# Will this change to a Trainium2 kernel pass its check?

The kernel runs 3 model parts in a row (tinystar, lstm, stablelm) on the 8 cores of one Trainium2 chip. It is written with Tile and Bass and kept as a source tree under src/, which a build step joins into one file. The check builds it, runs it in the instruction-level simulator with the race detector on, and compares the outputs with a reference. The source before the change passes.

## The change

~~~diff
--- a/src/common/norm.py
+++ b/src/common/norm.py
@@ -1,15 +1,21 @@
 from src.common.types import ALU, F32, P
 STATS, MOMENTS = 6, 2
-def normalize(core, out, x, width, eps, tag, chunk=384):
-    arena, nc = core.arena, core.nc
-    n = width // chunk
-    stats = arena.tile("small", [P, n, STATS], F32, at=0, name=f"{tag}_stats")
-    for i in range(n):
-        nc.vector.bn_stats(stats[:, i, :], x[:, i * chunk : (i + 1) * chunk])
-    moments = arena.tile("small", [P, MOMENTS], F32, at=128, name=f"{tag}_moments")
-    nc.vector.bn_aggr(moments[:], stats[:])
-    rstd = arena.tile("small", [P, 1], F32, at=160, name=f"{tag}_rstd")
-    nc.gpsimd.tensor_scalar(rstd[:], moments[:, 1:2], eps, None, ALU.add)
-    nc.gpsimd.tensor_tensor(rstd[:], rstd[:], core.half[:], ALU.pow)
-    nc.vector.tensor_scalar(out, x, moments[:, 0:1], rstd[:], ALU.subtract, ALU.mult)
+class Stats:
+    def __init__(self, core, x, width, tag, chunk=384):
+        self.core, self.x, self.chunk, self.tag, self.taken = core, x, chunk, tag, 0
+        self.tile = core.arena.tile("small", [P, width // chunk, STATS], F32, at=0, name=f"{tag}_stats")
+    def take(self):
+        i = self.taken
+        self.core.nc.vector.bn_stats(self.tile[:, i, :], self.x[:, i * self.chunk : (i + 1) * self.chunk])
+        self.taken += 1
+    def normalize(self, out, eps):
+        core, nc, arena = self.core, self.core.nc, self.core.arena
+        while self.taken < self.tile.shape[1]:
+            self.take()
+        moments = arena.tile("small", [P, MOMENTS], F32, at=128, name=f"{self.tag}_moments")
+        nc.vector.bn_aggr(moments[:], self.tile[:])
+        rstd = arena.tile("small", [P, 1], F32, at=160, name=f"{self.tag}_rstd")
+        nc.gpsimd.tensor_scalar(rstd[:], moments[:, 1:2], eps, None, ALU.add)
+        nc.gpsimd.tensor_tensor(rstd[:], rstd[:], core.half[:], ALU.pow)
+        nc.vector.tensor_scalar(out, self.x, moments[:, 0:1], rstd[:], ALU.subtract, ALU.mult)
 
--- a/src/common/vectors.py
+++ b/src/common/vectors.py
@@ -14,7 +14,7 @@
         view = self.rows[:].rearrange("n (p k) -> n k p", k=self.blocks)
         for k in range(self.blocks):
             core.nc.tensor.transpose(bank[:, k, :], view[:, k, :], core.consts.eye[0:n, 0:n])
-        core.nc.vector.tensor_copy(self.tile[:], bank[:])
+        core.nc.scalar.copy(self.tile[:], bank[:])
     def at(self, name, i, j):
         row = self.first[name] + i
         return self.tile[:, j, row : row + 1]
--- a/src/lstm/plan.py
+++ b/src/lstm/plan.py
@@ -5,6 +5,7 @@
     ("step", 3456),
     ("y1_mine", 2048),
     ("y1", 4096),
+    ("y0", 1536),
     ("y0t", 1408),
 ]
 WEIGHTS = {"w_in": 46080, "w_back": 54272, "lstm_o": 62464}
--- a/src/schedule.py
+++ b/src/schedule.py
@@ -36,17 +36,20 @@
             ])
         keys = Keys(core, "turn_keys")
         def idle(norm):
-            if norm == "m0":
+            if norm == "a0":
+                core.gains.turn("total")
+            elif norm == "m0":
                 first.extend(lstm_state.turn_state(core, *late[0], keys.role, "narrow"))
                 first.append(lstm_weights.turn_gate_biases(core, "up"))
+                core.stable_gains.turn("queries")
+                core.warm(4, "total")
             elif norm == "a1":
-                core.stable_gains.turn("total")
                 keys.turn_groups(1, "SS")
+                core.warm(3, "up_in")
             elif norm == "m1":
                 keys.turn_groups(1, "SS")
-        x, lstm_input = tinystar.run(core, x, load_rest, idle)
-        y0 = handover.round_output(core, x)
-        lstm_input.send_first(y0)
+                core.warm(5, "total")
+        y0, lstm_input = tinystar.run(core, x, load_rest, idle)
         keys.role = "late"
         core.nc.scalar.preload_act_table(ACT.Exp)
         core.stream.run_ahead(30)
--- a/src/stablelm/plan.py
+++ b/src/stablelm/plan.py
@@ -1,6 +1,5 @@
 FIXED = [("stable_gains_rows", 2048)]
 WORK = [
-    ("y0", 1536),
     ("values", 8192),
     ("sx", 2048),
     ("query_blocks", 2048),
--- a/src/stablelm/project.py
+++ b/src/stablelm/project.py
@@ -1,5 +1,5 @@
 from src.common.matmul import accumulate
-from src.common.norm import normalize
+from src.common.norm import Stats
 from src.common.types import ACT, ALU, BF16, F32, P, X
 from src.stablelm.config import BLOCKS, EPS, HEAD, HEADS, MINE, ROTARY, SEQS, UNIQUE
 def take_rows(core, rows):
@@ -10,7 +10,7 @@
     return x
 def normed(core, x):
     xn = core.arena.tile("sxn", [P, UNIQUE], BF16, name="sxn")
-    normalize(core, xn[:], x[:], UNIQUE, EPS, "s", chunk=512)
+    Stats(core, x[:], UNIQUE, "s", chunk=512).normalize(xn[:], EPS)
     return xn
 def turned(core, xn):
     arena, nc = core.arena, core.nc
--- a/src/tinystar/ffn.py
+++ b/src/tinystar/ffn.py
@@ -1,6 +1,6 @@
 from src.common.exchange import PairExchange
 from src.common.matmul import accumulate
-from src.common.types import ACT, ALU, BF16, F32, P
+from src.common.types import ACT, BF16, F32, P
 from src.tinystar.config import HIDDEN, KT, TOKENS, WIDTH
 from src.tinystar.output import HALVES
 from src.tinystar.weights import CHUNKS
@@ -8,8 +8,9 @@
 PER_BANK = 3
 def open_exchange(core, i):
     h = core.arena.tile("h_in", [P, KT, TOKENS], BF16, name=f"h_in{i}")
-    sums = core.arena.tile("partial_in", [P, WIDTH], F32, name=f"partial_in{i}")
-    return PairExchange(core, [h[:], sums[:]]), h, sums
+    sums = [core.arena.tile("sums_in", [P, WIDTH // 2], BF16, at=WIDTH * n, name=f"sums_in{i}{n}") for n in range(2)]
+    outs = [h, *sums]
+    return PairExchange(core, [out[:] for out in outs]), outs
 def up(core, i, h, weights, hid, role):
     nc = core.nc
     for group in range(BLOCKS // PER_BANK):
@@ -21,32 +22,35 @@
         for j in blocks:
             bias = core.gains.at("b_up", CHUNKS * i + j // KT, j % KT)
             nc.scalar.activation(hid[:, j, :], bank[:, j % PER_BANK, :], ACT.Gelu_apprx_tanh, bias=bias)
-def down(core, i, weights, hid, role, half, bias=False):
-    lo, hi = HALVES[half]
+def down(core, i, weights, hid, role, half, first=None, between=None):
+    nc, (lo, hi) = core.nc, HALVES[half]
     bank = core.arena.bank(role, [P, WIDTH // 2], F32, turn=half, name=f"{role}{i}_bank{half}")
     pairs = [(hid[:, k, :], weights[k // KT][:, k % KT, lo:hi]) for k in range(BLOCKS)]
-    if bias:
-        pairs.insert(0, (core.consts.ones[0:1, 0:TOKENS], core.rows.at("b_down", WIDTH * i + lo, hi - lo)))
-    accumulate(core.nc, bank[:], pairs)
+    if first:
+        pairs.insert(0, first)
+    accumulate(nc, bank[:], pairs[: BLOCKS // 2], stop=False)
+    if between:
+        between()
+    accumulate(nc, bank[:], pairs[BLOCKS // 2 :], start=False, stop=first is None)
     return bank
-def feed_forward(core, i, x, h, exchange, h_in, sums_in):
+def feed_forward(core, i, h, exchange, outs, finish, between=None):
     arena, nc = core.arena, core.nc
     core.stream.open(f"h{i}", exchange.send(h[:], 0))
     own, other = (arena.tile("hid", [P, BLOCKS, TOKENS], BF16, at=3072 * n, name=f"hid{i}{n}") for n in range(2))
     ups = [core.stream.get(f"up{i}{j}", ahead=0) for j in range(CHUNKS)]
     downs = [core.stream.get(f"down{i}{j}", ahead=0) for j in range(CHUNKS)]
-    core.stream.run_ahead(4)
+    core.stream.run_ahead(8)
     up(core, i, h, ups, own, "up")
-    up(core, i, h_in, ups, other, "up_in")
-    partial = arena.tile("partial", [P, WIDTH], F32, name=f"partial{i}")
+    up(core, i, outs[0], ups, other, "up_in")
     for half, copy in enumerate((nc.vector.tensor_copy, nc.scalar.copy)):
-        lo, hi = HALVES[half]
-        copy(partial[:, lo:hi], down(core, i, downs, other, "down_in", half)[:])
-    core.stream.open(f"sums{i}", exchange.send(partial[:], 1))
-    banks = [down(core, i, downs, own, "down", half, bias=True) for half in range(2)]
-    core.stream.run_ahead(4)
+        partial = arena.tile("partial", [P, WIDTH // 2], BF16, at=WIDTH * half, name=f"partial{i}{half}")
+        copy(partial[:], down(core, i, downs, other, "down_in", half)[:])
+        marks = exchange.send(partial[:], 1 + half)
+    core.stream.open(f"sums{i}", marks)
+    core.stream.run_ahead(8)
     for half, (lo, hi) in enumerate(HALVES):
-        nc.vector.tensor_tensor(x[:, lo:hi], x[:, lo:hi], banks[half][:], ALU.add)
-        if half == 0:
-            nc.vector.tensor_tensor(x[:], x[:], sums_in[:], ALU.add)
+        bias = core.consts.ones[0:1, 0:TOKENS], core.rows.at("b_down", WIDTH * i + lo, hi - lo)
+        bank = down(core, i, downs, own, "down", half, bias, between if half else None)
+        nc.tensor.matmul(bank[:], core.consts.eye[:], outs[1 + half][:], start=False, stop=True)
+        finish(half, bank)
 
--- a/src/tinystar/handover.py
+++ b/src/tinystar/handover.py
@@ -1,12 +1,29 @@
 from src.common.exchange import Exchange, store_on_first
-from src.common.types import BF16, P
+from src.common.types import ALU, BF16, P
 from src.tinystar.config import KT, TOKENS, WIDTH
+from src.tinystar.output import HALVES
 FIRST, STEP = 32, 12
 PARTS = [(0, 2), *((t, t + 1) for t in range(2, 8))]
-def round_output(core, x):
-    y0 = core.arena.tile("y0", [P, WIDTH], BF16, name="y0")
-    core.nc.vector.tensor_copy(y0[:], x[:])
-    return y0
+class End:
+    def __init__(self, core, x):
+        self.core, self.x = core, x
+        self.y0 = core.arena.tile("y0", [P, WIDTH], BF16, name="y0")
+        self.bank = None
+    def finish(self, half, bank):
+        lo, hi = HALVES[half]
+        self.core.nc.vector.tensor_tensor(self.y0[:, lo:hi], self.x[:, lo:hi], bank[:], ALU.add)
+        if half:
+            self.turn(range(KT // 2, KT))
+    def turn_first(self):
+        self.bank = self.core.arena.bank("narrow", [P, KT, TOKENS], BF16, turn=0, name="y0t_bank")
+        self.turn(range(KT // 2))
+    def turn(self, blocks):
+        for k in blocks:
+            self.core.nc.tensor.transpose(self.bank[:, k, :], self.y0[:, k * P : (k + 1) * P], self.core.consts.eye[:])
+    def send(self):
+        lstm_input = Input(self.core)
+        lstm_input.send_first(self.bank)
+        return self.y0, lstm_input
 class Input:
     def __init__(self, core):
         self.core, self.tiles, self.packed, at = core, [], [], 0
@@ -17,11 +34,8 @@
         self.exchange = Exchange(core, [self.out(0)])
     def out(self, part):
         return self.tiles[part][:].rearrange("p r k m -> p r (k m)")
-    def send_first(self, y0):
-        arena, nc, at = self.core.arena, self.core.nc, 0
-        bank = arena.bank("narrow", [P, KT, TOKENS], BF16, turn=0, name="y0t_bank")
-        for k in range(KT):
-            nc.tensor.transpose(bank[:, k, :], y0[:, k * P : (k + 1) * P], self.core.consts.eye[:])
+    def send_first(self, bank):
+        arena, nc = self.core.arena, self.core.nc
         lo, hi = FIRST, FIRST + STEP * PARTS[0][1]
         first = arena.tile("y0t", [P, KT, hi - lo], BF16, at=0, name="y0t_first")
         nc.vector.tensor_copy(first[:], bank[:, :, lo:hi])
--- a/src/tinystar/layer.py
+++ b/src/tinystar/layer.py
@@ -1,12 +1,14 @@
+from functools import partial
 from concourse import bass
-from src.common.types import BF16, F32, P
+from src.common.norm import Stats
+from src.common.types import ALU, BF16, F32, P
 from src.common.exchange import Exchange
 from src.tinystar.attend import Attention
 from src.tinystar.config import HEAD, HEADS, LAYERS, TOKENS, WIDTH
-from src.tinystar.handover import Input
+from src.tinystar.handover import End
 from src.tinystar.project import keys_and_values, normed, queries
 from src.tinystar.ffn import feed_forward, open_exchange
-from src.tinystar.output import attention_output
+from src.tinystar.output import HALVES, attention_output
 def load_tokens(core, ins):
     raw = core.arena.tile("x_first", [P, WIDTH], BF16, name="x_first")
     rows = ins["tinystar_x"].rearrange("(m c) d -> c m d", c=8)
@@ -26,17 +28,18 @@
 def run(core, x, load_rest, idle):
     raw, x = x, core.arena.tile("x", [P, WIDTH], F32, name="x")
     core.warm(26, "wide")
+    stats = Stats(core, raw[:], WIDTH, "a0")
     for i in range(LAYERS):
         every = core.arena.tile("kv_all", [P, 8, 2 * HEAD], BF16, name=f"kv_all{i}")
         exchange = Exchange(core, [every[:]])
-        before = None if i else lambda: core.gains.turn("total")
-        h = normed(core, x if i else raw, i, "g_a", "b_a", f"a{i}", before)
+        h = normed(core, stats, i, "g_a", "b_a", lambda: idle(f"a{i}"))
         if i == 0:
             core.nc.scalar.copy(x[:], raw[:])
             qt, kt = padded(core)
         keys_and_values(core, i, h, every, exchange)
-        exchange, h_in, sums_in = open_exchange(core, i)
-        core.warm(3, "turn_keys")
+        exchange, outs = open_exchange(core, i)
+        if i == 0:
+            core.warm(3, "turn_keys")
         queries(core, i, h, qt)
         attention = Attention(core, i, qt, kt)
         if i == 0:
@@ -45,12 +48,17 @@
             load_rest()
         attention.take(every)
         mix = attention.run()
-        attention_output(core, i, x, mix)
-        idle(f"m{i}")
-        h = normed(core, x, i, "g_m", "b_m", f"m{i}")
-        feed_forward(core, i, x, h, exchange, h_in, sums_in)
-        if i == LAYERS - 1:
-            lstm_input = Input(core)
-        idle(f"a{i + 1}")
-    return x, lstm_input
+        stats = Stats(core, x[:], WIDTH, f"m{i}")
+        attention_output(core, i, x, mix, stats)
+        h = normed(core, stats, i, "g_m", "b_m", lambda: idle(f"m{i}"))
+        if i < LAYERS - 1:
+            stats = Stats(core, x[:], WIDTH, f"a{i + 1}")
+            feed_forward(core, i, h, exchange, outs, partial(add, core, x, stats))
+    end = End(core, x)
+    feed_forward(core, i, h, exchange, outs, end.finish, end.turn_first)
+    return end.send()
+def add(core, x, stats, half, bank):
+    lo, hi = HALVES[half]
+    core.nc.vector.tensor_tensor(x[:, lo:hi], x[:, lo:hi], bank[:], ALU.add)
+    stats.take()
 
--- a/src/tinystar/output.py
+++ b/src/tinystar/output.py
@@ -2,12 +2,14 @@
 from src.common.types import ALU, F32, P
 from src.tinystar.config import PAIRS, TOKENS, WIDTH
 HALVES = columns(WIDTH, WIDTH // 2)
-def attention_output(core, i, x, mix):
+def attention_output(core, i, x, mix, stats):
     w, nc = core.stream.get(f"o{i}"), core.nc
-    core.warm(4, "total")
-    for turn, (lo, hi) in enumerate(HALVES):
-        bank = core.arena.bank("queries", [P, WIDTH // 2], F32, turn=turn, name=f"o{i}_bank{turn}")
-        pairs = [(mix[:, k, :], w[:, k, lo:hi]) for k in range(PAIRS)]
-        accumulate(nc, bank[:], pairs + [(core.consts.ones[0:1, 0:TOKENS], core.rows.at("b_o", WIDTH * i + lo, hi - lo))])
+    banks = [core.arena.bank("queries", [P, WIDTH // 2], F32, turn=n, name=f"o{i}_bank{n}") for n in range(2)]
+    for bank, (lo, hi) in zip(banks, HALVES):
+        nc.tensor.matmul(bank[:], core.consts.ones[0:1, 0:TOKENS], core.rows.at("b_o", WIDTH * i + lo, hi - lo), start=True, stop=False)
+    core.warm(3, "total")
+    for bank, (lo, hi) in zip(banks, HALVES):
+        accumulate(nc, bank[:], [(mix[:, k, :], w[:, k, lo:hi]) for k in range(PAIRS)], start=False)
         nc.vector.tensor_tensor(x[:, lo:hi], x[:, lo:hi], bank[:], ALU.add)
+        stats.take()
 
--- a/src/tinystar/plan.py
+++ b/src/tinystar/plan.py
@@ -13,7 +13,7 @@
     ("rows", 9728),
     ("wkv", 1536),
 ]
-IN_RING = [("h_in", 1536), ("partial", 3072), ("partial_in", 3072)]
+IN_RING = [("h_in", 1536), ("partial", 1536), ("sums_in", 1536)]
 SHARED = {"const_raw": "hid", "kv": "mixed", "x_first": "mix", "gains_rows": "x"}
 BANKS = {
     "wide": (0, 2, 2),
--- a/src/tinystar/project.py
+++ b/src/tinystar/project.py
@@ -1,16 +1,12 @@
 from src.common.matmul import accumulate
-from src.common.norm import normalize
 from src.common.transpose import turn_blocks
 from src.common.types import BF16, F32, P
 from src.tinystar.config import BLOCK_TOKENS, EPS, HEAD, KT, PAIRS, TOKENS, WIDTH
-def normed(core, x, i, gain, bias, tag, before=None):
-    arena = core.arena
+def normed(core, stats, i, gain, bias, before):
+    arena, tag = core.arena, stats.tag
     xn = arena.tile("xn", [P, WIDTH], BF16, name=f"{tag}_xn")
-    normalize(core, xn[:], x[:], WIDTH, EPS, tag)
-    if before:
-        before()
-    else:
-        core.warm(7, "total")
+    stats.normalize(xn[:], EPS)
+    before()
     h = arena.tile("h", [P, KT, TOKENS], BF16, name=f"{tag}_h")
     view = xn[:].rearrange("t (p k) -> t k p", k=KT)
     column = lambda name: lambda k: core.gains.at(name, i, k)
~~~

## Review

The change moves y0 between plans, halves the partial tiles, splits the pair exchange into three sends and reshapes norm statistics. Which files make up src, so that the arena, exchange and stream code can be opened?

~~~text
$ wc -l src/*
    1 src/NAME
  206 src/build.py
   24 src/common/arena.py
   47 src/common/consts.py
   24 src/common/core.py
   73 src/common/exchange.py
    7 src/common/matmul.py
   14 src/common/norm.py
    4 src/common/order.py
   21 src/common/pipe.py
   37 src/common/plan.py
    2 src/common/ring.py
   57 src/common/stream.py
   21 src/common/transpose.py
    9 src/common/types.py
   33 src/common/vectors.py
   41 src/late.py
   24 src/loads.py
    5 src/lstm/config.py
   51 src/lstm/layer.py
   37 src/lstm/output.py
   11 src/lstm/plan.py
   26 src/lstm/state.py
   47 src/lstm/step.py
   34 src/lstm/weights.py
   22 src/main.py
   55 src/schedule.py
   30 src/stablelm/cache.py
   12 src/stablelm/config.py
   61 src/stablelm/layer.py
   44 src/stablelm/mix.py
   20 src/stablelm/output.py
   38 src/stablelm/plan.py
   69 src/stablelm/project.py
   40 src/stablelm/scores.py
   52 src/stablelm/softmax.py
   23 src/stablelm/weights.py
  115 src/tinystar/attend.py
   14 src/tinystar/config.py
   51 src/tinystar/ffn.py
   46 src/tinystar/handover.py
   55 src/tinystar/layer.py
   12 src/tinystar/output.py
   28 src/tinystar/plan.py
   45 src/tinystar/project.py
   26 src/tinystar/weights.py
 1714 total
~~~

The listing gives 46 files, with placement likely decided in src/common/arena.py and src/common/plan.py. How does the arena place a tile given its plan, and what do at and turn mean there?

~~~text
$ cat -n src/common/arena.py | sed -n '1,24p'
1	from src.common.plan import BANKS, BANK_BYTES, SPOTS
2	class Arena:
3	    def __init__(self, stack, tc):
4	        self.tc = tc
5	        self.sbuf = stack.enter_context(tc.sbuf_pool(name="arena", bufs=1))
6	        self.psum = stack.enter_context(tc.psum_pool(name="banks", bufs=1))
7	        self.count = 0
8	    def tile(self, spot, shape, dtype, at=0, name=None):
9	        first, size = SPOTS[spot]
10	        need = _free_bytes(shape, dtype)
11	        assert at + need <= size, f"{spot}: {at} + {need} bytes do not fit in {size}"
12	        self.count += 1
13	        return self.sbuf.tile(shape, dtype, name=name or f"{spot}_{self.count}", offset=first + at)
14	    def bank(self, role, shape, dtype, turn=0, name=None):
15	        first, width, slots = BANKS[role]
16	        assert _free_bytes(shape, dtype) <= width * BANK_BYTES, f"{role}: {shape} does not fit in {width} banks"
17	        self.count += 1
18	        bank = first + width * (turn % slots)
19	        return self.psum.tile(shape, dtype, name=name or f"{role}_{self.count}", offset=bank * BANK_BYTES)
20	def _free_bytes(shape, dtype):
21	    size = 4 if "32" in str(dtype) else 2
22	    for n in shape[1:]:
23	        size *= n
24	    return size
~~~

The listing gave src/common/plan.py 37 lines. How are the regions of FIXED, WORK, IN_RING and SHARED turned into byte offsets, and are there asserts on size?

~~~text
$ cat -n src/common/plan.py | sed -n '1,37p'
1	from src.common.ring import SLOT, SLOTS
2	from src.lstm import plan as lstm
3	from src.stablelm import plan as stablelm
4	from src.tinystar import plan as tinystar
5	SBUF_BYTES = 192 * 1024
6	BANK_BYTES = 2048
7	SPOTS = {}
8	BANKS = tinystar.BANKS | lstm.BANKS | stablelm.BANKS
9	def lay(first, table, limit=SBUF_BYTES):
10	    for name, size in table:
11	        assert name not in SPOTS and first % 32 == 0, name
12	        SPOTS[name] = (first, size)
13	        first += size
14	    assert first <= limit, f"{table[-1][0]} ends at {first}, {first - limit} bytes too far"
15	    return first
16	RING = lay(0, [
17	    ("fixed", 32),
18	    ("consts", 2688),
19	    ("gains", 384),
20	    ("stable_gains", 128),
21	    ("angles", 32),
22	    ("rows_late", 2560),
23	    ("small", 1024),
24	    *lstm.FIXED,
25	    *stablelm.FIXED,
26	])
27	KEYS = lay(RING, [("ring", SLOT * (SLOTS + 1))])
28	WORK = lay(KEYS, [("keys", 65536)])
29	lay(RING + SLOT * SLOTS, tinystar.IN_RING, KEYS)
30	lay(WORK, tinystar.WORK)
31	lay(WORK, lstm.WORK + stablelm.WORK)
32	GAP = RING + stablelm.GAP
33	lay(GAP, stablelm.EARLY, GAP + stablelm.GAP_BYTES)
34	lay(GAP, stablelm.LATE, GAP + stablelm.GAP_BYTES)
35	for table in (tinystar.SHARED, stablelm.SHARED):
36	    for spot, owner in table.items():
37	        SPOTS[spot] = SPOTS[owner]
~~~

The listing gave src/common/exchange.py 73 lines. How does PairExchange allocate semaphores and counts per output, and does it accept three outputs instead of two?

~~~text
$ cat -n src/common/exchange.py | sed -n '1,73p'
1	from concourse import mybir
2	from concourse.libnrt import ArmIdentity, PhysicalAddress, logical_to_physical_core_id
3	from concourse.replica_groups import get_dma_mask_from_physical
4	from src.common.types import CORES, GROUP
5	def route(arm, to):
6	    phys = logical_to_physical_core_id(arm.logical - arm.logical % CORES + to, arm.node_id_4)
7	    target = PhysicalAddress.from_phys(phys, arm.node_id_4)
8	    return target.pnc, target.rid, get_dma_mask_from_physical(arm.pa.phys, target.phys)
9	def arriving_on_first():
10	    sums = {}
11	    for k in range(128):
12	        _, _, mask = route(arm := ArmIdentity(k, n=128), 0)
13	        sums.setdefault(arm.logical - arm.logical % CORES, []).append(bin(mask).count("1"))
14	    (total,) = {sum(counts) for counts in sums.values()}
15	    return total
16	def arriving_from_partner():
17	    arms = [ArmIdentity(k, n=128) for k in range(128)]
18	    (count,) = {bin(route(arm, arm.logical % CORES ^ 1)[2]).count("1") for arm in arms}
19	    return count
20	class Exchange:
21	    def __init__(self, core, outs=(), firsts=(), stream=None):
22	        self.core, self.outs, self.firsts, self.left = core, list(outs), list(firsts), len(outs) + len(firsts)
23	        self.local_inc = core.nc.gpsimd.remote_dma_broadcast_local_sem_inc
24	        ties = {} if outs else dict(alternate_barrier_sems=True)
25	        shared = [*self.outs, *(out for out, _ in self.firsts)]
26	        stream = stream if outs else "first"
27	        self.manager = core.tc.collective(replica_groups=GROUP, shared_outs=shared, sems=2 * self.left, stream=stream, **ties)
28	        self.collective = self.manager.__enter__()
29	    def _sent(self):
30	        self.left -= 1
31	        if not self.left:
32	            self.manager.__exit__(None, None, None)
33	    def send(self, mine, pattern, sizes=None, part=0):
34	        cc, out = self.collective, self.outs[part]
35	        recv, local = cc.sems[2 * part : 2 * part + 2]
36	        inc = cc.remote_dma_broadcast_einops(out, mine, remote_sem=recv, repeat=pattern, sizes=sizes, local_sem=local)
37	        sent = cc.wait_inc(local, self.local_inc, acquire_for_writing=[mine])
38	        arrived = cc.wait_inc(recv, inc, acquire=[out])
39	        self._sent()
40	        return sent, arrived
41	    def send_to_first(self, parts):
42	        cc = self.collective
43	        for arm in self.core.tc.SwitchCoreId([mybir.EngineType.Pool], n=128):
44	            rank = arm.logical % CORES
45	            pid, routing_id, mask = route(arm, 0)
46	            for n, mine in parts.items():
47	                recv, local = cc.sems[2 * (len(self.outs) + n) : 2 * (len(self.outs) + n) + 2]
48	                at = dict(pid=pid, routing_id=routing_id, dma_engine_mask=mask)
49	                cc.remote_dma(self.firsts[n][1](rank), mine, remote_sem=recv, local_sem=local, **at)
50	                cc.wait_inc(local, bin(mask).count("1"), acquire_for_writing=[mine])
51	                if rank == 0:
52	                    cc.wait_inc(recv, arriving_on_first(), acquire=[self.firsts[n][0]])
53	        for _ in parts:
54	            self._sent()
55	class PairExchange:
56	    def __init__(self, core, outs):
57	        self.core, self.outs, self.left = core, list(outs), len(outs)
58	        self.manager = core.tc.collective(replica_groups=GROUP, shared_outs=self.outs, sems=2 * self.left, stream="first", alternate_barrier_sems=True)
59	        self.collective = self.manager.__enter__()
60	    def send(self, mine, part):
61	        cc = self.collective
62	        recv, local = cc.sems[2 * part : 2 * part + 2]
63	        for arm in self.core.tc.SwitchCoreId([mybir.EngineType.Pool], n=128):
64	            pid, routing_id, mask = route(arm, arm.logical % CORES ^ 1)
65	            cc.remote_dma(self.outs[part], mine, remote_sem=recv, local_sem=local, pid=pid, routing_id=routing_id, dma_engine_mask=mask)
66	        sent = cc.wait_inc(local, arriving_from_partner(), acquire_for_writing=[mine])
67	        arrived = cc.wait_inc(recv, arriving_from_partner(), acquire=[self.outs[part]])
68	        self.left -= 1
69	        if not self.left:
70	            self.manager.__exit__(None, None, None)
71	        return sent, arrived
72	def store_on_first(core, engine, out, source):
73	    engine.dma_start(out=out, in_=source, cond=core.pid < 1)
~~~

The listing gave src/common/stream.py 57 lines. What do open, get and run_ahead do?

~~~text
$ cat -n src/common/stream.py | sed -n '1,57p'
1	from src.common.order import wait_for
2	from src.common.ring import SLOT, SLOTS
3	from src.common.types import BF16
4	SEMAPHORES = 12
5	IN_FLIGHT = 4
6	RUN = 4608
7	class Load:
8	    def __init__(self, name, shape, parts, spot=None, at=0, run=RUN):
9	        self.name, self.shape, self.parts, self.spot, self.at, self.run = name, shape, parts, spot, at, run
10	class Gate:
11	    def __init__(self, name):
12	        self.name = name
13	class Stream:
14	    def __init__(self, core, items):
15	        self.core, self.items, self.next, self.slot, self.count = core, list(items), 0, 0, 0
16	        self.landed = [core.tc.alloc_semaphore(f"landed{i}") for i in range(SEMAPHORES)]
17	        self.tiles, self.marks, self.gate, self.sections = {}, {}, None, []
18	    def open(self, name, marks=(None, None)):
19	        self.marks[name], self.marks[name + "+"] = marks
20	    def start(self, name):
21	        while name not in self.tiles:
22	            self._step()
23	    def run_ahead(self, count):
24	        for _ in range(count):
25	            if self.next == len(self.items) or (isinstance(self.items[self.next], Gate) and self.items[self.next].name not in self.marks):
26	                return
27	            self._step()
28	    def get(self, name, ahead=4):
29	        self.start(name)
30	        self.run_ahead(ahead)
31	        return self.tiles[name]
32	    def _step(self):
33	        item, core = self.items[self.next], self.core
34	        self.next += 1
35	        if isinstance(item, Gate):
36	            self.gate = self.marks[item.name] or self.gate
37	            return
38	        if item.spot is None:
39	            spot, at = "ring", self.slot % SLOTS * SLOT
40	            self.slot += 1
41	        else:
42	            spot, at = item.spot, item.at
43	        tile = core.arena.tile(spot, item.shape, BF16, at=at, name=f"w_{item.name}")
44	        landed = self.landed[self.count % SEMAPHORES]
45	        self.count += 1
46	        done = {(landed, 16 * len(item.parts)): [tile[:]]}
47	        with core.tc.tile_critical(name=f"load_{item.name}", done=done) as section:
48	            for pick, source in item.parts:
49	                core.nc.sync.dma_start(out=pick(tile), in_=source, max_dma_last_dim=item.run).then_inc(landed, 16)
50	        if self.gate is not None:
51	            wait_for(core.tc, section, self.gate.ins.name, "bulk loads wait for the exchange")
52	        self.sections.append(section)
53	        if len(self.sections) > IN_FLIGHT:
54	            wait_for(core.tc, section, self.sections[-1 - IN_FLIGHT].name, "an exchange queues behind loads in flight")
55	        self.tiles[item.name] = tile
56	def whole(tile):
57	    return tile[:]
~~~

Arena tiles sit at SPOTS offset plus at, with a size assert; PairExchange takes two semaphores per part; a Gate blocks run_ahead until marked. The hazards are h_in, partial and sums_in laid one after another in the ring tail, y0 overlapping tinystar spots, and bank sharing through narrow and queries. What do the tinystar tables place where?

~~~text
$ cat -n src/tinystar/plan.py | sed -n '1,28p'
1	WORK = [
2	    ("kt", 4096),
3	    ("vo", 2048),
4	    ("qt", 3072),
5	    ("x", 3072),
6	    ("xn", 1536),
7	    ("h", 1536),
8	    ("kv_all", 2048),
9	    ("pt", 3072),
10	    ("mix", 1536),
11	    ("mixed", 768),
12	    ("hid", 6144),
13	    ("rows", 9728),
14	    ("wkv", 1536),
15	]
16	IN_RING = [("h_in", 1536), ("partial", 3072), ("partial_in", 3072)]
17	SHARED = {"const_raw": "hid", "kv": "mixed", "x_first": "mix", "gains_rows": "x"}
18	BANKS = {
19	    "wide": (0, 2, 2),
20	    "queries": (0, 1, 2),
21	    "turn_keys": (2, 1, 2),
22	    "narrow": (4, 1, 3),
23	    "total": (7, 1, 1),
24	    "up": (4, 1, 4),
25	    "up_in": (0, 1, 4),
26	    "down_in": (4, 1, 2),
27	    "down": (6, 1, 2),
28	}
~~~

WORK puts x at 9216 to 12288 (4096+2048+3072, then 3072 bytes); narrow starts at bank 4 like down_in and up. End allocates y0 before the last feed_forward while x, hid and rows are still used. Which lstm table receives y0, and at which offset does it lie?

~~~text
$ cat -n src/lstm/plan.py | sed -n '1,11p'
1	FIXED = [("state", 3072), ("cell", 768), ("state_mine", 384), ("h0", 2048), ("c0", 256), ("lstm_b_o", 256), ("gate_bias", 32)]
2	WORK = [
3	    ("xt", 9216),
4	    ("x_mine", 1536),
5	    ("step", 3456),
6	    ("y1_mine", 2048),
7	    ("y1", 4096),
8	    ("y0t", 1408),
9	]
10	WEIGHTS = {"w_in": 46080, "w_back": 54272, "lstm_o": 62464}
11	BANKS = {"gates": (0, 1, 3), "rows": (3, 1, 1)}
~~~

In lstm order y0 now spans 20352 to 21888 (9216+1536+3456+2048+4096, plus 1536) and y0t 21888 to 23296, with values still at 23296. That crosses pt, mix, mixed and hid. run_ahead grows from 4 to 8 in feed_forward. In which order do the gates and the loads stand in the stream items?

~~~text
$ cat -n src/loads.py | sed -n '1,24p'
1	from src.common.stream import Gate
2	from src.lstm import weights as lstm
3	from src.stablelm import cache
4	from src.stablelm import weights as stablelm
5	from src.tinystar import weights as tinystar
6	def bulk(core, ins):
7	    keys = [cache.key_load(ins, g) for g in range(16)]
8	    values = [cache.value_load(ins, g) for g in range(16)]
9	    w_in, w_back, lstm_o = lstm.loads(ins, core.pid)
10	    sq, sk, sv, so = stablelm.loads(ins)
11	    kv0, q0, o0, up0, down0 = tinystar.loads(ins, 0)
12	    kv1, q1, o1, up1, down1 = tinystar.loads(ins, 1)
13	    return [
14	        kv0, q0,
15	        Gate("kv0"), o0, *up0, *down0, *keys[0:2],
16	        Gate("h0"), kv1, q1, *keys[2:4],
17	        Gate("sums0"), o1, keys[4],
18	        Gate("kv1"), *up1, *down1, w_in,
19	        Gate("h1"), w_back, keys[5],
20	        Gate("sums1"), lstm_o,
21	        Gate("xt"), *keys[6:8], sq, sk, sv, *keys[8:], *values[0:2], so,
22	        Gate("qkv"), *values[2:8],
23	        Gate("scores0"), *values[8:],
24	    ]
~~~

The gates stop run_ahead(8) at sums0, kv1, sums1 and xt. A further hazard is run_ahead(8) placing a load over up or down weights still to be read. Which ring slots or spots do the tinystar weights take?

~~~text
$ cat -n src/tinystar/weights.py | sed -n '1,26p'
1	from src.common.stream import Load, whole
2	from src.common.types import P
3	from src.tinystar.config import HEAD, HIDDEN, KT, WIDTH
4	CHUNKS = HIDDEN // WIDTH
5	def spread(ap):
6	    return ap.rearrange("(p k) n -> p k n", p=P)
7	def loads(ins, i):
8	    w = {k: ins[f"tinystar_w_{k}"][i] for k in ("q", "k", "v", "o", "up", "down")}
9	    kv = Load(f"kv{i}", [P, KT, 2 * HEAD], [
10	        (lambda t: t[:, :, 0:HEAD], spread(w["k"])),
11	        (lambda t: t[:, :, HEAD : 2 * HEAD], spread(w["v"])),
12	    ], spot="wkv")
13	    q = Load(f"q{i}", [P, KT, WIDTH], [(whole, spread(w["q"]))])
14	    o = Load(f"o{i}", [P, KT, WIDTH], [(whole, w["o"].rearrange("(k p) n -> p k n", p=P))])
15	    ups, downs = [], []
16	    for j in range(CHUNKS):
17	        cut = slice(j * WIDTH, (j + 1) * WIDTH)
18	        ups.append(Load(f"up{i}{j}", [P, KT, WIDTH], [(whole, spread(w["up"][:, cut]))]))
19	        downs.append(Load(f"down{i}{j}", [P, KT, WIDTH], [(whole, spread(w["down"][cut, :]))]))
20	    return kv, q, o, ups, downs
21	def column_vectors(ins):
22	    up = ins["tinystar_b_up"][:, :].rearrange("l (u n) -> (l u) n", u=CHUNKS)
23	    return [(k, ins[f"tinystar_{k}"][:, :]) for k in ("g_a", "b_a", "g_m", "b_m")] + [("b_up", up)]
24	def row_vectors(ins):
25	    flat = lambda k: ins[f"tinystar_{k}"][:, :].rearrange("l n -> (l n)").unsqueeze(0)
26	    return [(k, flat(k)) for k in ("b_k", "b_v", "b_q", "b_o", "b_down")]
~~~

Attention runs just before Stats is allocated in small and before the queries banks are opened early. Which spots, banks and engines does it use?

~~~text
$ cat -n src/tinystar/attend.py | sed -n '1,80p'
1	from src.common.consts import LEFT
2	from src.common.types import ACT, ALU, BF16, F32, P, XY
3	from src.tinystar.config import BLOCK_ROWS, BLOCK_TOKENS, HEAD, PAIRS, PHASE_TOKENS, ROWS, SCALE, TILES, TOKENS
4	ORDER = (2, 3, 1, 0)
5	TOPS = {-1: (3, 0), 1: (3, 1), 3: (3, 2), 6: (1, 0), 7: (1, 1), 8: (1, 2), 9: (0, 0), 10: (0, 1), 11: (0, 2)}
6	class Attention:
7	    def __init__(self, core, i, qt, kt):
8	        self.core, self.i, self.qt, (self.kt1, self.kt2), self.vo = core, i, qt, kt, None
9	        self.mix = core.arena.tile("mix", [P, PAIRS, TOKENS], BF16, name=f"mix{i}")
10	        self.narrow = self.wide = self.closed = 0
11	        self.pt, self.total, self.mixed, self.negmax = {}, {}, {}, {}
12	    def bank(self, role, shape, dtype, name):
13	        turn = getattr(self, role)
14	        setattr(self, role, turn + 1)
15	        return self.core.arena.bank(role, shape, dtype, turn=turn, name=f"{name}_{self.i}")
16	    def take(self, every):
17	        core, nc = self.core, self.core.nc
18	        self.vo = core.vo
19	        for half in range(2):
20	            bank = self.bank("narrow", [HEAD, 4, P], BF16, f"kt{half}")
21	            for j in range(4):
22	                nc.tensor.transpose(bank[:, j, :], every[:, 4 * half + j, 0:HEAD], core.consts.eye[:])
23	            blocks = slice(4 * half, 4 * half + 4)
24	            (nc.scalar.copy if half else nc.vector.tensor_copy)(self.kt1[0:HEAD, blocks, :], bank[:])
25	        nc.gpsimd.tensor_copy(self.kt2[0:HEAD, :, :], self.kt1[0:HEAD, :, :])
26	        nc.gpsimd.tensor_copy(self.vo[:, :, 0:HEAD], every[:, :, HEAD : 2 * HEAD])
27	    def diagonal(self, row, j, n):
28	        lo = LEFT + row - BLOCK_ROWS * j
29	        return self.core.consts.spread[:, lo : lo + n]
30	    def top(self, b, t):
31	        nc, consts = self.core.nc, self.core.consts
32	        if t == 0:
33	            self.negmax[b] = self.core.arena.tile("small", [P, TILES], BF16, at=192 + 32 * b, name=f"max{self.i}{b}")
34	        row = ROWS * b + P * t
35	        last = (row + P - 1) // BLOCK_ROWS
36	        bank = self.bank("wide", [P, 8, P], F32, f"s{b}{t}")
37	        for lo in range(0, last + 1, 4):
38	            hi = min(lo + 4, last + 1)
39	            masked = [j for j in range(lo, hi) if row < BLOCK_ROWS * (j + 1)]
40	            nc.tensor.matmul(bank[:, lo:hi, :], self.qt[:, row : row + P], self.kt1[:, lo:hi, :], start=True, stop=not masked)
41	            for j in masked:
42	                nc.tensor.matmul(bank[:, j, :], self.diagonal(row, j, P), consts.step[:], start=False, stop=j == masked[-1])
43	        nc.vector.tensor_reduce(self.negmax[b][:, t : t + 1], bank[:, 0 : last + 1, :], XY, ALU.max, negate=True)
44	    def spread_tops(self, b):
45	        core, nc = self.core, self.core.nc
46	        turned = self.bank("narrow", [TILES, P], BF16, f"maxt{b}")
47	        nc.tensor.transpose(turned[:], self.negmax[b][:], core.consts.eye[:])
48	        out = self.qt[HEAD : HEAD + 3, ROWS * b : ROWS * (b + 1)].rearrange("t (u r) -> t u r", u=TILES)
49	        source = turned[:].unsqueeze(1).to_broadcast([TILES, TILES, P])
50	        nc.vector.tensor_tensor(out, source, core.consts.split[:].rearrange("t (u r) -> t u r", u=TILES), ALU.mult)
51	    def weights(self, b, j):
52	        core, nc = self.core, self.core.nc
53	        first = P if j == 2 * b + 1 else 0
54	        n, row = ROWS - first, ROWS * b + first
55	        bank = self.bank("narrow", [P, ROWS], F32, f"t{b}{j}")
56	        masked = max(0, min(BLOCK_ROWS * (j + 1) - row, n))
57	        nc.tensor.matmul(bank[:, 0:n], self.kt2[:, j, :], self.qt[:, row : row + n], start=True, stop=not masked)
58	        if masked:
59	            nc.tensor.matmul(bank[:, 0:masked], core.consts.step[:], self.diagonal(row, j, masked), start=False, stop=True)
60	        pt = core.arena.tile("pt", [P, ROWS], BF16, at=768 * (j % 4), name=f"pt{self.i}{b}{j}")
61	        nc.scalar.activation(pt[:, first:ROWS], bank[:, 0:n], ACT.Exp, scale=SCALE)
62	        self.pt[j] = pt
63	    def gather_values(self, b, j):
64	        core, nc = self.core, self.core.nc
65	        if j == 0:
66	            self.total[b] = core.arena.bank("total", [P, TILES, HEAD + 1], F32, name=f"o{self.i}{b}")
67	        for t in range(1 if j == 2 * b + 1 else 0, TILES):
68	            last = 2 * b if t == 0 else 2 * b + 1
69	            nc.tensor.matmul(self.total[b][:, t, :], self.pt[j][:, P * t : P * (t + 1)], self.vo[:, j, 0 : HEAD + 1],
70	                             start=j == 0 and t == 0, stop=j == last, skip_group_check=True)
71	    def close(self, b):
72	        core, nc, total = self.core, self.core.nc, self.total[b]
73	        rec = core.arena.tile("small", [P, TILES], F32, at=320 + 32 * (self.closed % 2), name=f"rec{self.i}{b}")
74	        nc.vector.reciprocal(rec[:], total[:, :, HEAD])
75	        place = self.closed % 2
76	        self.closed += 1
77	        mixed = self.mixed[b] = core.arena.tile("mixed", [P, TILES, HEAD], BF16, at=384 * place, name=f"mixed{self.i}{b}")
78	        wide = rec[:].unsqueeze(2).to_broadcast([P, TILES, HEAD])
79	        nc.vector.tensor_tensor(mixed[:], total[:, :, 0:HEAD], wide, ALU.mult)
80	    def turn(self, b):
~~~

Attention puts small tiles at 192 and above, so stats at 0 with 48 bytes (2 chunks, 6 floats, 4 bytes), moments at 128 and rstd at 160 stay clear of it. Ring slots must be counted against the loads that run_ahead(8) can place. What are SLOT and SLOTS?

~~~text
$ grep -rnE . src/common/ring.py
1:SLOT = 9216
2:SLOTS = 7
~~~

SLOT 9216 and SLOTS 7 put q0, o0, up0, down0 in slots 0 to 5, q1 in 6, o1 in 0, up1 and down1 in 1 to 4. w_back, lstm_o and keys follow the gates that run_ahead(8) can pass. At which spots and offsets are those items placed, and who reads them?

~~~text
$ grep -rnE 'Load\(|WEIGHTS|spot=|stream\.(get|start|run_ahead|open)|normalize\(|handover\.' src
src/tinystar/handover.py:29:        self.core.stream.open("xt", self.send(0, self.exchange, 0))
src/tinystar/output.py:6:    w, nc = core.stream.get(f"o{i}"), core.nc
src/tinystar/layer.py:44:            core.stream.start("up00")
src/tinystar/project.py:9:    normalize(core, xn[:], x[:], WIDTH, EPS, tag)
src/tinystar/project.py:21:    w = core.stream.get(f"kv{i}")
src/tinystar/project.py:29:    core.stream.open(f"kv{i}", exchange.send(mine[:], "R (j m) f -> S (R m) j f", sizes={"m": 16}))
src/tinystar/project.py:32:    w = core.stream.get(f"q{i}")
src/tinystar/weights.py:9:    kv = Load(f"kv{i}", [P, KT, 2 * HEAD], [
src/tinystar/weights.py:12:    ], spot="wkv")
src/tinystar/weights.py:13:    q = Load(f"q{i}", [P, KT, WIDTH], [(whole, spread(w["q"]))])
src/tinystar/weights.py:14:    o = Load(f"o{i}", [P, KT, WIDTH], [(whole, w["o"].rearrange("(k p) n -> p k n", p=P))])
src/tinystar/weights.py:18:        ups.append(Load(f"up{i}{j}", [P, KT, WIDTH], [(whole, spread(w["up"][:, cut]))]))
src/tinystar/weights.py:19:        downs.append(Load(f"down{i}{j}", [P, KT, WIDTH], [(whole, spread(w["down"][cut, :]))]))
src/tinystar/ffn.py:34:    core.stream.open(f"h{i}", exchange.send(h[:], 0))
src/tinystar/ffn.py:36:    ups = [core.stream.get(f"up{i}{j}", ahead=0) for j in range(CHUNKS)]
src/tinystar/ffn.py:37:    downs = [core.stream.get(f"down{i}{j}", ahead=0) for j in range(CHUNKS)]
src/tinystar/ffn.py:38:    core.stream.run_ahead(4)
src/tinystar/ffn.py:45:    core.stream.open(f"sums{i}", exchange.send(partial[:], 1))
src/tinystar/ffn.py:47:    core.stream.run_ahead(4)
src/schedule.py:22:        core.stream.start("q0")
src/schedule.py:48:        y0 = handover.round_output(core, x)
src/schedule.py:52:        core.stream.run_ahead(30)
src/common/norm.py:3:def normalize(core, out, x, width, eps, tag, chunk=384):
src/common/stream.py:8:    def __init__(self, name, shape, parts, spot=None, at=0, run=RUN):
src/lstm/step.py:46:        self.core.stream.open(f"state{self.t}", self.exchange.send(mine[:], "R p f -> S p R f", part=self.part))
src/lstm/output.py:28:    core.stream.open("rows", exchange.send(flat, "R (c j) f -> S (j c) R f", sizes={"c": 8}))
src/lstm/layer.py:12:        self.w_in, self.w_back, self.w_o = stream.get("w_in"), stream.get("w_back"), stream.get("lstm_o")
src/lstm/layer.py:25:            self.core.stream.open(f"state{t}", self.input.send(ahead, following.exchange, 1))
src/lstm/plan.py:10:WEIGHTS = {"w_in": 46080, "w_back": 54272, "lstm_o": 62464}
src/lstm/weights.py:5:from src.lstm.plan import WEIGHTS
src/lstm/weights.py:12:        Load("w_in", [P, KT, 4, P], gate_blocks(ins["lstm_w_in"], pid), "ring", WEIGHTS["w_in"]),
src/lstm/weights.py:13:        Load("w_back", [P, KT, 4, P], gate_blocks(ins["lstm_w_back"], pid), "ring", WEIGHTS["w_back"]),
src/lstm/weights.py:14:        Load("lstm_o", [P, KT, P], [(whole, ins["lstm_w_o"][:, :].rearrange("(k p) n -> p k n", p=P))], "ring", WEIGHTS["lstm_o"]),
src/late.py:31:            kept = handover.send_output(core, y0)
src/late.py:34:            handover.store_output(core, kept, outs[0])
src/stablelm/mix.py:20:    values = {g: core.stream.get(f"values{g}", ahead=0) for g in groups}
src/stablelm/output.py:14:    w, bank = core.stream.get("so"), core.arena.bank("late", [P, MINE], F32, name="y2_bank")
src/stablelm/layer.py:38:    core.stream.open("qkv")
src/stablelm/layer.py:39:    core.stream.run_ahead(20)
src/stablelm/project.py:13:    normalize(core, xn[:], x[:], UNIQUE, EPS, "s", chunk=512)
(51 lines in all)
~~~

Loads passed by run_ahead(8) reach only tenants already read. The placements, banks and load slots show no collision. Does the changed kernel pass the check?

## Verdict

1. The change splits the partial sums into two BF16 sends, adds the received halves on the tensor engine, moves y0, splits the statistics and moves idle work into the norms.
2. Placement: y0 takes 20352 to 21888, over the end of pt and most of mix, last used in attention and its output product; hid starts at 22784. x ends at 12288. y0t, 21888 to 23296, reaches hid only after the last down products. values stays at 23296.
3. Statistics use small at 0, 128 and 160; attention starts at 192. The takes in attention_output and add follow the vector add of their half.
4. Banks: y0t_bank is bank 4, whose down_in reader precedes it; down uses 6 and 7. The two queries banks, 0 and 1, accumulate separately from total, 7.
5. Loads: run_ahead(8) stops at sums0, kv1, sums1 and xt. q1 takes slot 6 and o1 slot 0; w_back and lstm_o cover old down01 and q1. Those tenants were read earlier.
6. Exchange: each part has its own two semaphores.
7. Open: build.py with functools, turn_state, and BF16 rounding against the tolerance. The weightiest is rounding; all likely come out harmless.

Forecast: passes.

## The check

~~~text
tile_stack_tinystar_lstm_stablelm.py: 44 modules, 1586 lines
Relative error of output 0 in the simulator: 4.582e-03
Relative error of output 1 in the simulator: 4.905e-03
Relative error of output 2 in the simulator: 5.959e-03
1 passed
~~~

## What the pass rests on

The changed kernel passed, with relative errors of 4.582e-03, 4.905e-03 and 5.959e-03. y0 is now allocated before hid of the last layer, and its first half is written before the half 1 products read hid. How does the library describe the release of a tile whose bytes a later tile at a chosen offset takes?

~~~text
$ grep -rnE 'offset=|waiting for tile slot|overlap.*(tile|slot|release)|(tile|slot|release).*overlap' lib/concourse/tile.py
(nothing)
~~~

The documentation pages may state it in words. What do they say of a tile slot, its release, and a deadlock between slots?

~~~text
$ grep -rnE 'offset=.*tile|tile.*offset=|tile slot|slot.*(release|deadlock)|overlapping tile' docs
(library or docs, not printed)
~~~

lib/concourse/tile.py had no match; docs/trainium-docs/programming-models/02-tile.md lines 48 to 61 treat offsets, with a tile's first write waiting for earlier written tiles on its bytes. What decides the order, allocation or first write, and what follows when two overlapping tiles are interleaved?

~~~text
$ cat -n docs/trainium-docs/programming-models/02-tile.md | sed -n '46,66p'
(library or docs, not printed)
~~~

The page showed that a first write, not the allocation, waits for the last use of tiles written earlier on its bytes. y0 is first written in finish(0), before the half 1 products read hid. Does exchanging the y0 and y0t lines in src/lstm/plan.py, which puts y0 at 21760 to 23296 across hid at 22784, make the check fail?

The y0 line ahead of y0t ends y0 at 21888, below hid at 22784. Exchanged, y0 ends at 23296 and shares 512 bytes with the first half of hid. Its first write, after half 0, must then wait for the last hid read, in the second group of half 1 products. Those stand on the tensor engine behind turn_first's transposes, which wait for y0. The build should therefore find a cycle between the write of y0, the transposes and the last products.

~~~diff
--- a/src/lstm/plan.py
+++ b/src/lstm/plan.py
@@ -5,8 +5,8 @@
     ("step", 3456),
     ("y1_mine", 2048),
     ("y1", 4096),
+    ("y0t", 1408),
     ("y0", 1536),
-    ("y0t", 1408),
 ]
 WEIGHTS = {"w_in": 46080, "w_back": 54272, "lstm_o": 62464}
 BANKS = {"gates": (0, 1, 3), "rows": (3, 1, 1)}
~~~

The build should stop with a deadlock from Tile's scheduler: the first write of y0 waits for hid's release, and the last hid products wait behind transposes that need y0.

~~~text
tile_stack_tinystar_lstm_stablelm.py: 44 modules, 1586 lines
E   concourse.bass_interp.DeadlockException: Deadlock detected!
E   Tile y0_1957 (needed by I-2592, InstTensorTensor from src/tinystar/handover.py:14) is waiting for a slot of tag 'offset=176736 bytes=1536 bufs=1 align_bytes=32' of pool 'arena' (bufs=1); live tiles on the bytes of that tag's free slots: hid10_2089.
E   If tiles on the same bytes must be live at the same time, give one of them other bytes, for example with offset= or a larger ring window.
Core 0 deadlocked waiting for tile slot y0_1957 (space=SB, bytes=196608, tag=Some("offset=176736 bytes=1536 bufs=1 align_bytes=32_arena_95")) in I-2592
(cores stuck: [0]; every core's waits and its program are in check.log)
1 failed
~~~

## Why

The change moves y0 in src/lstm/plan.py to 20352 to 21888, apart from hid, which starts at 22784. In the last layer, End.finish first writes y0 ahead of the half 1 down products that read hid10, and turn_first puts transposes of y0 between those products. By docs/trainium-docs/programming-models/02-tile.md, a tile placed with offset= has its first write held until tiles written earlier on the same bytes are used for the last time. With the y0 and y0t lines exchanged, y0 ended at 23296, and Tile's scheduler stopped the build: y0, needed by src/tinystar/handover.py:14, waited for its slot while hid10 was live. The transposes' share is not isolated. In these versions y0 held on bytes apart from hid, or on shared bytes when written after the last down products, and failed on shared bytes when first written before those.

Read before the verdict: src/common/arena.py:1-24, src/common/plan.py:1-37, src/common/exchange.py:1-73, src/common/stream.py:1-57, src/tinystar/plan.py:1-28, src/lstm/plan.py:1-11, src/loads.py:1-24, src/tinystar/weights.py:1-26, src/tinystar/attend.py:1-80.
